# Will this change to a Trainium2 kernel pass its check?

The kernel runs 3 model parts in a row (wan, longf, mobilellm) on the 8 cores of one Trainium2 chip. It is written with Tile and Bass and kept as a source tree under src/, which a build step joins into one file. The check builds it, runs it in the instruction-level simulator with the race detector on, and compares the outputs with a reference. The source before the change passes.

## The change

~~~diff
--- a/src/common/exchange.py
+++ b/src/common/exchange.py
@@ -78,6 +78,10 @@
                 engine.wait_ge(t.line.sent, t.leave)
             engine.clobber_nop([engine.lower_ap(s if _is_ap(s) else s[:]) for s in srcs])
             engine.nop().then_inc(gone, 1)
+    def hello(self, arena):
+        dst, src = arena.next("hello"), arena.next("hello")
+        self.nc.gpsimd.memset(src[:], 0.0)
+        return self.swap("hello", dst, src)
     def swap(self, name, dst, src, line=None):
         return self.post(name, lambda r: [Send(r ^ 1, dst[:], src[:])], [dst], [src], line=line)
     def pair_lines(self, n):
--- a/src/schedule.py
+++ b/src/schedule.py
@@ -20,6 +20,7 @@
 from src.wan import layer as wan
 from src.wan import output as wan_output
 from src.wan import plan as wan_plan
+from src.wan import start as wan_start
 def run(tc, ins, outs, sbuf, psum):
     nc = tc.nc
     stages = wan_plan.STAGES + longf_plan.STAGES + mobilellm_plan.STAGES
@@ -28,6 +29,7 @@
     ctx.net, ctx.tables = Net(tc), Tables(nc)
     holds = [nc.dram_tensor(f"y{i}_hold", shape, BF16) for i, shape in enumerate(([1024, 1536], [640, 768]))]
     with tc.manual_schedule():
+        wan_start.tokens(ctx)
         ctx.rank = nc.partition_id()
         ctx.stream = Stream(tc, arena, wan_plan.loads(ins, ctx.rank) + longf_plan.loads(ins) + mobilellm_plan.loads(ins), "w_up.4")
         ctx.consts = consts.Consts(ctx)
--- a/src/wan/layer.py
+++ b/src/wan/layer.py
@@ -2,31 +2,24 @@
 from src.wan import attention, cross, ffn, ln1, mod, proj, reduce, source, start
 from src.wan.config import HEADS, T
 from src.wan.proj import TURN
-def begin(ctx, clear_first, fetch_more):
-    a = ctx.arena
+def begin(ctx):
     start.inputs(ctx)
     mod.activate(ctx)
-    clear_first(ctx)
-    ctx.stream.ahead(3)
+    ctx.stream.ahead(2)
+    ctx.net.hello(ctx.arena)
     start.vectors(ctx)
-    ctx.stream.ahead(4)
-    start.source_vectors(ctx)
-    start.memory_rows(ctx)
-    ctx.stream.ahead(3)
-    start.more_vectors(ctx)
-    fetch_more()
     ctx.consts.cast()
     mod.condition(ctx)
-    res = [a.next("x0h") for _ in range(2)]
     for t in range(2):
         ln1.stats(ctx, t)
-    ln1.normalize(ctx, 0)
-    drain(mod.own_part(ctx, ["w_mod_a"]))
-    ln1.normalize(ctx, 1)
+    norm, own = [ln1.normalize(ctx, t) for t in range(2)], mod.own_part(ctx, ["w_mod_a"])
+    play((norm[0], 1), (norm[1], 1), (own, None))
+    ctx.stream.hold(ctx.net, ctx.mod_sent[2])
+    ctx.stream.ahead(3)
+    play((norm[0], None), (norm[1], None))
     start.products(ctx)
     drain(mod.land(ctx, 0, ctx.nc.tensor))
     ln1.modulate(ctx)
-    return res
 def after_keys(ctx, res):
     start.rotary(ctx)
     yield
@@ -35,7 +28,7 @@
         yield
     start.source_products(ctx)
     yield
-def keys(ctx):
+def keys(ctx, fetch_more):
     a, nc, vec = ctx.arena, ctx.nc, ctx.vecs["early"]
     sq, sums = a.next("sq"), []
     def done(j, xg):
@@ -45,6 +38,13 @@
     yield from proj.heads(ctx, "w_k", lambda k: a["hT"][:, :, k, :], lambda i: vec.col("g_kn", i), lambda i: a["bg"][:, 6 + i:7 + i],
                           lambda i: vec.col("b_k", i), sq, done)
     t = proj.post_key_sums(ctx, "kstat", sq, "kstat", "kstat_in")
+    ctx.stream.hold(ctx.net, t)
+    ctx.stream.ahead(2)
+    start.memory_rows(ctx)
+    start.source_vectors(ctx)
+    ctx.stream.ahead(3)
+    start.more_vectors(ctx)
+    fetch_more()
     yield
     rk = a.next("rk")
     proj.key_scale(ctx, "kstat", t, "kstat", "kstat_in", rk)
@@ -53,10 +53,11 @@
         nc.vector.tensor_mul(a["k_own"][:, 2 * j:2 * j + 2, :], sums[j][:], wide)
     ctx.k_sent = ctx.net.gather("k", *ctx.k_in, a["k_own"])
     yield
-def values(ctx):
+def values(ctx, clear_first):
     a = ctx.arena
     yield from proj.values(ctx, "w_v", lambda t, k: a["hT"][:, t, k, :], a["v_own"])
     ctx.v_sent = ctx.net.gather("v", *ctx.v_in, a["v_own"])
+    clear_first(ctx)
     yield
 def queries(ctx):
     a, nc, vec = ctx.arena, ctx.nc, ctx.vecs["early"]
@@ -82,8 +83,9 @@
 def run(ctx, clear_first, fetch_more, prepare, half_done):
     a, net, nc = ctx.arena, ctx.net, ctx.nc
     ctx.k_in, ctx.v_in, ctx.sums = [a.next("k_in") for _ in range(3)], [a.next("v_in") for _ in range(3)], {}
-    res = begin(ctx, clear_first, fetch_more)
-    k, v, small = keys(ctx), values(ctx), after_keys(ctx, res)
+    res = [a.next("x0h") for _ in range(2)]
+    begin(ctx)
+    k, v, small = keys(ctx, fetch_more), values(ctx, clear_first), after_keys(ctx, res)
     play((k, 1), (small, 1), (k, HEADS + 1), (small, 1), (v, 2), (k, None), (v, None), (small, 1), (queries(ctx), None), (small, None))
     ctx.stream.hold(net, ctx.arrivals[-1])
     drain(mod.own_part(ctx, ["w_mod_b.0", "w_mod_b.1"]), source_positions(ctx))
--- a/src/wan/ln1.py
+++ b/src/wan/ln1.py
@@ -5,15 +5,17 @@
 from src.wan.mod import mod
 RING = (4, 5, 6, 7)
 def stats(ctx, t):
-    row_stats(ctx, ctx.arena["mv"][:, t, :], ctx.arena["bn"][:, t], ctx.arena["x_rows"][:, t, :], EPS)
+    row_stats(ctx, ctx.arena["mv"][:, t, :], ctx.arena["bn"][:, t], ctx.arena[f"x_rows{t}"][:], EPS)
 def normalize(ctx, t):
     nc, a = ctx.nc, ctx.arena
-    x, n, mv, nT = a["x_rows"], a["n_rows"], a["mv"], a["nT"]
-    nc.vector.tensor_scalar(n[:, t, :], x[:, t, :], mv[:, t, 0:1], mv[:, t, 1:2], op0=ALU.subtract, op1=ALU.mult)
-    rows_to_cols(ctx, RING, n[:, t], KT, lambda k0, m, ps: nc.vector.tensor_copy(nT[:, t, k0:k0 + m, :], ps[:, :, :]), 6)
+    x, n, mv, nT = a[f"x_rows{t}"], a["n_rows"], a["mv"], a["nT"]
+    nc.vector.tensor_scalar(n[:, t, :], x[:], mv[:, t, 0:1], mv[:, t, 1:2], op0=ALU.subtract, op1=ALU.mult)
+    yield
+    rows_to_cols(ctx, RING, n[:, t], KT, lambda k0, m, ps: (nc.scalar.copy if k0 else nc.vector.tensor_copy)(nT[:, t, k0:k0 + m, :], ps[:, :, :]), 6)
+    yield
 def residual(ctx, t, half_res):
     nc = ctx.nc
-    rows_to_cols(ctx, RING, ctx.arena["x_rows"][:, t], KT, lambda k0, m, ps: nc.scalar.mul(half_res[:, k0:k0 + m, :], ps[:, :, :], 0.5), 6)
+    rows_to_cols(ctx, RING, ctx.arena[f"x_rows{t}"], KT, lambda k0, m, ps: nc.scalar.mul(half_res[:, k0:k0 + m, :], ps[:, :, :], 0.5), 6)
 def modulate(ctx):
     nc, a = ctx.nc, ctx.arena
     nT, h, plus = a["nT"], a["hT"], a["mod_plus"]
--- a/src/wan/plan.py
+++ b/src/wan/plan.py
@@ -16,7 +16,7 @@
         Buf("mod_own", (128, 6), F32, s, "w_att", copies=2), Buf("mod_rows", (6, 128), F32, s, "w_att", copies=2),
         Buf("mods_rows", (48, 128), F32, s, "w_att", copies=2), Buf("mods", (128, 72), F32, s, "w_down"),
         Buf("mod_plus", (128, 2, KT), F32, s, "w_up"), Buf("mod_bias", (128, 3, KT), F32, s, "w_down"),
-        Buf("x_rows", (128, 2, 1536), BF16, s, "w_q"), Buf("n_rows", (128, 2, 1536), BF16, s, "w_mod"),
+        *(Buf(f"x_rows{t}", (128, 1536), BF16, s, "w_q") for t in range(2)), Buf("hello", (1, 8), F32, s, "w_kv", copies=2), Buf("n_rows", (128, 2, 1536), BF16, s, "w_mod"),
         Buf("bn", (128, 2, 3, 6), F32, s, s), Buf("mv", (128, 2, 2), F32, s, s),
         Buf("nT", (128, 2, KT, 128), BF16, s, "w_mod"),
         Buf("mem_rows", (128, 2, 1536), BF16, s, "w_mem"), Buf("memT", (128, KT, MEM), BF16, "w_q", "w_mem"),
--- a/src/wan/start.py
+++ b/src/wan/start.py
@@ -3,11 +3,13 @@
 from src.common.vectors import Vectors
 from src.wan.config import KT
 RING = (4, 5, 6, 7)
+def tokens(ctx):
+    for t in range(2):
+        x = ctx.arena[f"x_rows{t}"]
+        fetch(ctx, ctx.nc.sync, f"x{t}", [(x[:], ctx.ins["wan_x"][128 * t:128 * t + 128, :])], [x])
 def inputs(ctx):
     nc, a, ins = ctx.nc, ctx.arena, ctx.ins
     fetch(ctx, nc.scalar, "cond", [(a["cond_rows"][:], ins["wan_cond"].rearrange("o (t p) -> (o t) p", p=128))], [a["cond_rows"]])
-    x = a["x_rows"]
-    fetch(ctx, nc.scalar, "x", [(x[:, t, :], ins["wan_x"][128 * t:128 * t + 128, :]) for t in range(2)], [x])
     ctx.vecs["b_mod"] = Vectors(ctx, "b_", [("b_mod", ins["wan_b_mod"])], nc.scalar)
 def vectors(ctx):
     ctx.vecs["early"] = Vectors(ctx, "e_", [(n, ctx.ins["wan_" + n]) for n in ("b_q", "b_k", "g_qn", "g_kn")], ctx.nc.scalar)
~~~

## Review

Nothing has been printed yet besides the change, which moves fetches, adds a hello swap and splits x_rows into two tiles. Which files and lines of src define the names that the change touches, such as hold, ahead, mod_sent, own_part, x_rows, clear_first and fetch_more?

~~~text
$ grep -rnE 'x_rows|mod_sent|clear_first|fetch_more|def (hold|ahead|own_part|fetch|play|drain|rows_to_cols|row_stats|next|post|swap|gather)\b|"hello"' src
src/wan/layer.py:5:def begin(ctx, clear_first, fetch_more):
src/wan/layer.py:9:    clear_first(ctx)
src/wan/layer.py:17:    fetch_more()
src/wan/layer.py:82:def run(ctx, clear_first, fetch_more, prepare, half_done):
src/wan/layer.py:85:    res = begin(ctx, clear_first, fetch_more)
src/wan/start.py:9:    x = a["x_rows"]
src/wan/plan.py:19:        Buf("x_rows", (128, 2, 1536), BF16, s, "w_q"), Buf("n_rows", (128, 2, 1536), BF16, s, "w_mod"),
src/wan/mod.py:17:def own_part(ctx, slots):
src/wan/mod.py:33:    ctx.mod_sent = n, dst, ctx.net.post(f"mod{n}", lambda r: [Send(q, dst[n * r:n * r + n, :], rows[0:n], 8) for q in range(RANKS)], [dst], [rows])
src/wan/mod.py:36:    nc, a, (n, rows, t) = ctx.nc, ctx.arena, ctx.mod_sent
src/wan/ln1.py:8:    row_stats(ctx, ctx.arena["mv"][:, t, :], ctx.arena["bn"][:, t], ctx.arena["x_rows"][:, t, :], EPS)
src/wan/ln1.py:11:    x, n, mv, nT = a["x_rows"], a["n_rows"], a["mv"], a["nT"]
src/wan/ln1.py:16:    rows_to_cols(ctx, RING, ctx.arena["x_rows"][:, t], KT, lambda k0, m, ps: nc.scalar.mul(half_res[:, k0:k0 + m, :], ps[:, :, :], 0.5), 6)
src/mobilellm/layer.py:13:def clear_first(ctx):
src/schedule.py:35:        rest = wan.run(ctx, lambda c: (longf_qkv.halo_buffers(c), mobilellm.clear_first(c)), lambda: (longf_start.fetches(ctx), mobilellm_start.fetches(ctx)),
src/common/transpose.py:2:def rows_to_cols(ctx, ring, rows, tiles, emit, per_bank=8):
src/common/arena.py:57:    def next(self, name):
src/common/stream.py:27:    def ahead(self, n=1):
src/common/stream.py:34:    def hold(self, net, t):
src/common/order.py:1:def drain(*stages):
src/common/order.py:8:def play(*steps):
src/common/exchange.py:43:    def post(self, name, table, dsts, srcs, after=None, line=None):
src/common/exchange.py:81:    def swap(self, name, dst, src, line=None):
src/common/exchange.py:89:    def gather(self, name, near, far, hop, src):
src/common/fetch.py:1:def fetch(ctx, engine, name, pairs, tiles):
src/common/norms.py:13:def row_stats(ctx, out, scratch, rows, eps):
~~~

The grep gave definition lines for most names: hold and ahead in stream.py, post and swap in exchange.py, own_part in mod.py. How does exchange.py build a transfer, which semaphores does it increment, and which engine does each wait stand on?

~~~text
$ cat -n src/common/exchange.py | sed -n '1,80p'
1	from dataclasses import dataclass
2	from concourse.replica_groups import get_cc_xor_peer_info
3	N_ARMS = 128
4	RANKS = 8
5	@dataclass
6	class Send:
7	    to: int
8	    out: object
9	    src: object
10	    engines: int = 16
11	    def count(self, rank):
12	        return min(self.engines, 16 if (self.to ^ rank) < 4 else 8)
13	@dataclass
14	class Line:
15	    recv: object
16	    sent: object
17	    arrived: int = 0
18	    left: int = 0
19	@dataclass
20	class Transfer:
21	    line: Line
22	    arrive: int
23	    leave: int
24	    dsts: list
25	    srcs: list
26	def _mask(full, n):
27	    bits = [b for b in range(16) if full >> b & 1][:n]
28	    return sum(1 << b for b in bits)
29	class Net:
30	    def __init__(self, tc):
31	        self.tc, self.nc, self.open, self.shared = tc, tc.nc, {}, {}
32	        self.lines, self.turn, self.pairs = 0, 0, [[], []]
33	    def _peer(self, arm, rank, to, n):
34	        p = get_cc_xor_peer_info(arm.logical, rank ^ to, node_id_4=arm.node_id_4)
35	        return dict(pid=p.peer_pid, routing_id=p.peer_routing_id, dma_engine_mask=_mask(p.peer_dma_mask, n))
36	    def local(self, name):
37	        if name not in self.shared:
38	            self.shared[name] = self.tc.alloc_semaphore("net_" + name)
39	        return self.shared[name]
40	    def line(self, name):
41	        self.lines += 1
42	        return Line(*(self.tc.alloc_semaphore(f"{name}{self.lines}_{end}", fresh=True) for end in ("recv", "sent")))
43	    def post(self, name, table, dsts, srcs, after=None, line=None):
44	        nc = self.nc
45	        sends = {r: table(r) for r in range(RANKS)}
46	        arrive = {r: sum(s.count(q) for q in sends for s in sends[q] if s.to == r) for r in range(RANKS)}
47	        leave = {r: sum(s.count(r) for s in sends[r]) for r in range(RANKS)}
48	        line = line or self.line(name)
49	        all_in, all_out = max(arrive.values()), max(leave.values())
50	        line.arrived, line.left = line.arrived + all_in, line.left + all_out
51	        t = Transfer(line, line.arrived, line.left, dsts, srcs)
52	        posted = self.local("posted")
53	        with self.tc.tile_critical(done={(posted, 1): srcs + dsts}):
54	            if after is not None:
55	                nc.gpsimd.wait_ge(after.line.recv, after.arrive)
56	            for arm in nc.gpsimd.switch_core_id(n=N_ARMS):
57	                r = arm.logical % RANKS
58	                for s in sends[r]:
59	                    nc.gpsimd.remote_dma(s.out, s.src, remote_sem=line.recv, local_sem=line.sent, **self._peer(arm, r, s.to, s.count(r)))
60	                for sem, short in ((line.recv, all_in - arrive[r]), (line.sent, all_out - leave[r])):
61	                    if short:
62	                        nc.gpsimd.sem_inc(sem, short)
63	            nc.gpsimd.nop().then_inc(posted, 1)
64	        self.open[name] = t
65	        return t
66	    def land(self, t, engine):
67	        here = self.local(f"here_{engine.engine.name}")
68	        with self.tc.tile_critical(done={(here, 1): t.dsts}):
69	            engine.wait_ge(t.line.recv, t.arrive)
70	            engine.clobber_nop([engine.lower_ap(d if _is_ap(d) else d[:]) for d in t.dsts])
71	            engine.nop().then_inc(here, 1)
72	        t.dsts = []
73	    def retire(self, engine, *names):
74	        ts = [self.open.pop(name) for name in names]
75	        srcs, gone = [s for t in ts for s in t.srcs], self.local(f"gone_{engine.engine.name}")
76	        with self.tc.tile_critical(done={(gone, 1): srcs}):
77	            for t in ts:
78	                engine.wait_ge(t.line.sent, t.leave)
79	            engine.clobber_nop([engine.lower_ap(s if _is_ap(s) else s[:]) for s in srcs])
80	            engine.nop().then_inc(gone, 1)
~~~

exchange.py lines 53 to 63 put each post on the gpsimd engine, line 48 makes new recv and sent semaphores when no line is passed in, and lines 67 to 72 empty t.dsts on landing. How do ahead and hold in stream.py decide which loads are issued and what they wait for?

~~~text
$ cat -n src/common/stream.py | sed -n '1,60p'
1	from src.common.arena import Buf
2	from src.common.types import BF16
3	SLOT = 4608
4	SLOTS, MORE = 10, 3
5	def ring_bufs(stages, more_from):
6	    return [Buf("ring", (128, SLOT), BF16, stages[0], stages[-1], copies=SLOTS), Buf("ring_more", (128, SLOT), BF16, more_from, stages[-1], copies=MORE)]
7	class Load:
8	    def __init__(self, name, *parts):
9	        self.name, self.parts = name, parts
10	    def issue(self, tc, slot, sem):
11	        with tc.tile_critical(done={(sem, 16 * len(self.parts)): [slot]}):
12	            for where, cols, src in self.parts:
13	                dst = view(slot, *where)
14	                tc.nc.sync.dma_start(out=dst if cols is None else dst[:, :, cols], in_=src).then_inc(sem, 16)
15	class Stream:
16	    def __init__(self, tc, arena, loads, grow_at):
17	        self.tc, self.arena, self.loads = tc, arena, list(loads)
18	        self.issued, self.slots = 0, {}
19	        self.sems = [tc.alloc_semaphore(f"ring{i}") for i in range(SLOTS + MORE)]
20	        self.order, turn = [], 0
21	        names = [load.name for load in self.loads]
22	        for n in range(len(names)):
23	            at = n - names.index(grow_at)
24	            joined = at >= 0 and at % (SLOTS + MORE) < MORE
25	            self.order.append(SLOTS + at % (SLOTS + MORE) if joined else turn % SLOTS)
26	            turn += not joined
27	    def ahead(self, n=1):
28	        for _ in range(min(n, len(self.loads) - self.issued)):
29	            load, place = self.loads[self.issued], self.order[self.issued]
30	            slot = self.arena.next("ring" if place < SLOTS else "ring_more")
31	            load.issue(self.tc, slot, self.sems[place])
32	            self.issued += 1
33	            self.slots[load.name] = slot
34	    def hold(self, net, t):
35	        here = net.local("held")
36	        with self.tc.tile_critical(done={(here, 1): []}):
37	            self.tc.nc.sync.wait_ge(t.line.recv, t.arrive)
38	            self.tc.nc.sync.nop().then_inc(here, 1)
39	    def get(self, name, off=0, parts=128, shape=None):
40	        while name not in self.slots:
41	            self.ahead()
42	        return view(self.slots[name], off, parts, shape)
43	def view(slot, off, parts, shape):
44	    n = 1
45	    for d in shape:
46	        n *= d
47	    assert off + n <= SLOT, (off, shape)
48	    flat = slot[0:parts, off:off + n]
49	    return flat if len(shape) == 1 else flat.rearrange("p (a b) -> p a b", a=shape[0])
50	def tall(src, cols):
51	    return src.rearrange("(k p) n -> p k n", p=128)[:, :, cols]
~~~

The exchange.py lines up to 80 showed post, land and retire, and the diff places hello directly after them. How does arena.py place a tile, and which order does next with copies follow?

~~~text
$ cat -n src/common/arena.py | sed -n '1,80p'
1	from dataclasses import dataclass
2	from concourse import mybir
3	BANK = 2048
4	LIMIT = 212_800
5	@dataclass(frozen=True)
6	class Buf:
7	    name: str
8	    shape: tuple
9	    dtype: object
10	    first: str
11	    last: str
12	    copies: int = 1
13	    @property
14	    def slot_bytes(self):
15	        n = 1
16	        for d in self.shape[1:]:
17	            n *= d
18	        return -(-n * mybir.dt.size(self.dtype) // 32) * 32
19	    @property
20	    def bytes(self):
21	        return self.slot_bytes * self.copies
22	def place(bufs, stages):
23	    at = {s: i for i, s in enumerate(stages)}
24	    span = {b.name: (at[b.first], at[b.last]) for b in bufs}
25	    long = lambda b: 1 + span[b.name][1] - span[b.name][0]
26	    for key in (lambda b: -b.bytes * long(b), lambda b: -b.bytes * long(b) ** 2, lambda b: -b.bytes * long(b) ** 0.5,
27	                lambda b: (-long(b), -b.bytes), lambda b: -b.bytes, lambda b: (span[b.name][0], -b.bytes)):
28	        placed, lost = _lowest(sorted(bufs, key=key), span)
29	        if not lost:
30	            return placed
31	    raise AssertionError(f"SBUF plan: no room for {lost}")
32	def _lowest(bufs, span):
33	    placed = {}
34	    for b in bufs:
35	        lo, hi = span[b.name]
36	        assert lo <= hi, b.name
37	        taken = sorted((placed[o.name], placed[o.name] + o.bytes) for o in bufs
38	                       if o.name in placed and span[o.name][0] <= hi and lo <= span[o.name][1])
39	        off = 0
40	        for a, z in taken:
41	            if off + b.bytes <= a:
42	                break
43	            off = max(off, z)
44	        if off + b.bytes > LIMIT:
45	            return placed, b.name
46	        placed[b.name] = off
47	    return placed, None
48	class Arena:
49	    def __init__(self, pool, bufs, stages):
50	        self.pool, self.bufs = pool, {b.name: b for b in bufs}
51	        assert len(self.bufs) == len(bufs), "two buffers of one name"
52	        self.offsets, self.made, self.turn = place(bufs, stages), {}, {}
53	    def __getitem__(self, name):
54	        if name not in self.made:
55	            self.made[name] = self.next(name)
56	        return self.made[name]
57	    def next(self, name):
58	        b = self.bufs[name]
59	        turn = self.turn[name] = self.turn.get(name, -1) + 1
60	        off = self.offsets[name] + b.slot_bytes * (turn % b.copies)
61	        return self.pool.tile(list(b.shape), b.dtype, name=f"{name}_{turn}", offset=off)
62	class Banks:
63	    def __init__(self, pool):
64	        self.pool, self.turn, self.count = pool, {}, 0
65	    def take(self, ring, shape, dtype):
66	        turn = self.turn[ring] = self.turn.get(ring, -1) + 1
67	        self.count += 1
68	        bank = ring[turn % len(ring)]
69	        return self.pool.tile(list(shape), dtype, name=f"ps{self.count}", offset=bank * BANK)
~~~

stream.py shows that the sync engine carries the loads, so a hold blocks later ones; arena.py lines 37 to 46 reuse bytes by declared stage span. Which stages and spans does wan/plan.py give to x_rows and the tiles around it, and what is the order of loads?

~~~text
$ cat -n src/wan/plan.py | sed -n '1,80p'
1	from concourse import bass
2	from src.common.arena import Buf
3	from src.common.stream import Load, tall
4	from src.common.types import BF16, F32
5	from src.wan.config import FF_OWN, KT, MEM, T, UP_TILES
6	STAGES = ["w_start", "w_mod", "w_kv", "w_q", "w_mem", "w_att", "w_cross", "w_ln2", "w_up", "w_down", "w_out"]
7	def bufs():
8	    s = "w_start"
9	    return [
10	        Buf("cond_rows", (12, 128), BF16, s, s), Buf("condT", (128, 12), BF16, s, "w_att"),
11	        Buf("b_vrows", (72, 128), BF16, s, s), Buf("b_vcols", (128, 72), F32, s, "w_att"),
12	        Buf("e_vrows", (24, 128), BF16, s, "w_mod"), Buf("e_vcols", (128, 24), F32, s, "w_q"),
13	        Buf("w_vrows", (96, 128), BF16, s, "w_mem"), Buf("w_vcols", (128, 96), F32, s, "w_down"),
14	        Buf("s_vrows", (8, 128), BF16, s, "w_mem"), Buf("s_vcols", (128, 8), F32, s, "w_mem"),
15	        Buf("bg", (128, 12), F32, s, "w_q"), Buf("gg", (128, 2), F32, s, "w_mem"), Buf("bg_source", (128, 2), F32, s, "w_mem"),
16	        Buf("mod_own", (128, 6), F32, s, "w_att", copies=2), Buf("mod_rows", (6, 128), F32, s, "w_att", copies=2),
17	        Buf("mods_rows", (48, 128), F32, s, "w_att", copies=2), Buf("mods", (128, 72), F32, s, "w_down"),
18	        Buf("mod_plus", (128, 2, KT), F32, s, "w_up"), Buf("mod_bias", (128, 3, KT), F32, s, "w_down"),
19	        Buf("x_rows", (128, 2, 1536), BF16, s, "w_q"), Buf("n_rows", (128, 2, 1536), BF16, s, "w_mod"),
20	        Buf("bn", (128, 2, 3, 6), F32, s, s), Buf("mv", (128, 2, 2), F32, s, s),
21	        Buf("nT", (128, 2, KT, 128), BF16, s, "w_mod"),
22	        Buf("mem_rows", (128, 2, 1536), BF16, s, "w_mem"), Buf("memT", (128, KT, MEM), BF16, "w_q", "w_mem"),
23	        Buf("ck_part", (128, 2, MEM), BF16, "w_mem", "w_att"), Buf("cv_part", (128, 2, 192), BF16, "w_mem", "w_att"),
24	        Buf("ck_sq", (128, 2, MEM), BF16, "w_mem", "w_mem"), Buf("ck_sum", (1, MEM), F32, "w_mem", "w_att"), Buf("ck_sums", (8, MEM), F32, s, "w_att"),
25	        Buf("x0h", (128, KT, 128), BF16, s, "w_cross", copies=2), Buf("x2h", (128, 2, KT, 128), BF16, "w_up", "l_in"),
26	        Buf("hT", (128, 2, KT, 128), BF16, "w_mod", "w_q"),
27	        Buf("cs_rows", (128, 2, 2, 64), BF16, s, "w_kv"), Buf("cs_twice", (128, 2, 2, 128), BF16, s, "w_kv"),
28	        Buf("cosT", (128, T), F32, s, "w_q"), Buf("sinT", (128, T), F32, s, "w_q"),
29	        Buf("xg", (128, 2, T), BF16, "w_kv", "w_q", copies=3), Buf("sq", (128, 6, T), BF16, "w_kv", "w_q"),
30	        Buf("t1", (128, 2, T), F32, "w_kv", "w_q", copies=2), Buf("t3", (128, 2, T), F32, "w_kv", "w_kv", copies=3),
31	        Buf("kstat", (128, T), F32, "w_kv", "w_q"), Buf("kstat_in", (128, T), F32, s, "w_kv"),
32	        Buf("rk", (128, T), F32, "w_kv", "w_att", copies=2),
33	        Buf("qstat", (128, 2), F32, s, "w_down"), Buf("qstat_in", (128, 2), F32, s, "w_down"), Buf("rq", (128, 2), F32, s, "w_down"),
34	        Buf("ck", (128, 6, MEM), BF16, s, "w_ln2"), Buf("cv", (128, 2, 768), BF16, s, "w_ln2"),
35	        Buf("k_own", (128, 6, T), BF16, "w_kv", "w_att"), Buf("k_in", (128, 6, T), BF16, s, "w_att", copies=3),
36	        Buf("v_own", (128, 2, 768), BF16, "w_kv", "w_att"), Buf("v_in", (128, 2, 768), BF16, s, "w_att", copies=3),
37	        Buf("qT", (128, 6, T), BF16, "w_q", "w_att"),
38	        Buf("p", (128, 1024), BF16, "w_att", "w_ln2", copies=3),
39	        Buf("pT", (128, 8, 128), BF16, "w_att", "w_ln2", copies=2),
40	        Buf("st", (128, 8), F32, s, "w_down", copies=6),
41	        Buf("mixT", (128, 6, 128), BF16, "w_att", "w_up", copies=2),
42	        Buf("x1", (128, KT, 128), BF16, "w_att", "w_ln2", copies=2), Buf("x2", (128, KT, 128), BF16, "w_cross", "w_up", copies=2),
43	        Buf("part", (128, 4, 128), BF16, "w_att", "l_qkv", copies=6),
44	        Buf("in_o", (128, 4, 128), BF16, "w_q", "w_cross", copies=6),
45	        Buf("in_co", (128, 4, 128), BF16, "w_att", "w_up", copies=6),
46	        Buf("in_down", (128, 4, 128), BF16, "w_ln2", "l_qkv", copies=6),
47	        Buf("cqT", (128, 6, 128), BF16, "w_att", "w_ln2", copies=2), Buf("csq", (128, 6, 128), BF16, "w_att", "w_cross", copies=1),
48	        Buf("cstat", (128, 1), F32, s, "w_down", copies=2), Buf("cstat_in", (128, 1), F32, s, "w_down", copies=2),
49	        Buf("rc", (128, 1), F32, s, "w_down", copies=2),
50	        Buf("mean", (128, 128), F32, "w_ln2", "w_up", copies=2), Buf("rstd", (128, 128), F32, "w_ln2", "w_up", copies=2),
51	        Buf("sq2", (128, KT, 128), BF16, "w_ln2", "w_up"),
52	        Buf("h2T", (128, KT, 128), BF16, "w_ln2", "w_up", copies=2),
53	        Buf("hid", (128, UP_TILES, T), BF16, "w_up", "w_down"),
54	        Buf("x3T", (128, KT, T), BF16, "w_down", "l_qkv"), Buf("x3b", (128, 8, 6, 32), BF16, "w_down", "l_att"),
55	        Buf("y_rows", (128, 2, 1536), BF16, "w_out", "m_out"),
56	    ]
57	def loads(ins, rank):
58	    out = [Load("w_mod_a", ((0, 128, (12, 384)), None, tall(ins["wan_w_mod"], bass.ds(rank * 384, 384))))]
59	    def tall12(w, c, n=384):
60	        out.append(Load(f"{w}.{c}", ((0, 128, (12, n)), None, tall(ins["wan_" + w], slice(384 * c, 384 * c + n)))))
61	    for w in ("w_k", "w_v", "w_q"):
62	        for c in range(2):
63	            tall12(w, c)
64	    for c in range(2):
65	        at = bass.ds(rank * 768 + 3072 + 384 * c, 384)
66	        out.append(Load(f"w_mod_b.{c}", ((0, 128, (12, 384)), None, tall(ins["wan_w_mod"], at))))
67	    out.append(Load("w_ckv", ((0, 128, (12, 192)), None, tall(ins["wan_w_ck"], slice(0, 192))),
68	                    ((12 * 192, 128, (12, 192)), None, tall(ins["wan_w_cv"], slice(0, 192)))))
69	    for w in ("w_o", "w_cq", "w_co"):
70	        for c in range(2):
71	            if w == "w_cq":
72	                tall12(w, c)
73	            else:
74	                out.append(Load(f"{w}.{c}", ((0, 128, (6, 768)), None, tall(ins["wan_" + w], slice(768 * c, 768 * c + 768)))))
75	    for c in range(6):
76	        tall12("w_up", c, min(384, FF_OWN - 384 * c))
77	    down = ins["wan_w_down"]
78	    for c in range(6):
79	        cols = slice(256 * c, 256 * c + 256)
80	        out.append(Load(f"w_down.{c}", ((0, 128, (17, 256)), None, tall(down[0:17 * 128, :], cols)),
~~~

The diff changes mod_sent[2] into the argument of a hold on sync. In wan/mod.py, when is mod_sent set by own_part, does each yield stand before or after the post, and which engines do the work?

~~~text
$ cat -n src/wan/mod.py | sed -n '1,75p'
1	from src.common.matmul import accumulate
2	from src.common.tables import SILU
3	from src.common.types import ACT, ALU, BF16, F32
4	from src.common.exchange import RANKS, Send
5	from src.wan.config import KT
6	RING = (4, 5, 6, 7)
7	def condition(ctx):
8	    nc, a = ctx.nc, ctx.arena
9	    ps = ctx.banks.take(RING, (128, 12), BF16)
10	    nc.tensor.transpose(ps[:], a["cond_rows"][:], ctx.consts.ident[:12, :12])
11	    nc.vector.tensor_copy(a["condT"][:], ps[:])
12	    ctx.vecs["b_mod"].turn(RING)
13	def activate(ctx):
14	    rows = ctx.arena["cond_rows"]
15	    ctx.tables.use(SILU)
16	    ctx.nc.scalar.activation(rows[:], rows[:], ACT.Silu)
17	def own_part(ctx, slots):
18	    nc, a, n = ctx.nc, ctx.arena, 3 * len(slots)
19	    cond, ps, own, rows = a["condT"], ctx.banks.take((0,), (128, n), F32), a.next("mod_own"), a.next("mod_rows")
20	    for c, slot in enumerate(slots):
21	        w = ctx.stream.get(slot, shape=(12, 384))
22	        for j in range(3):
23	            accumulate(nc, ps[:, 3 * c + j:3 * c + j + 1],
24	                       [(w[:, k, 128 * j:128 * j + 128], cond[:, k:k + 1]) for k in range(KT)])
25	    yield
26	    nc.vector.tensor_copy(own[:, 0:n], ps[:])
27	    yield
28	    ps = ctx.banks.take((0,), (n, 128), F32)
29	    nc.tensor.transpose(ps[:], own[:, 0:n], ctx.consts.exact[:])
30	    yield
31	    nc.vector.tensor_copy(rows[0:n], ps[:])
32	    dst = a.next("mods_rows")
33	    ctx.mod_sent = n, dst, ctx.net.post(f"mod{n}", lambda r: [Send(q, dst[n * r:n * r + n, :], rows[0:n], 8) for q in range(RANKS)], [dst], [rows])
34	    yield
35	def land(ctx, at, engine):
36	    nc, a, (n, rows, t) = ctx.nc, ctx.arena, ctx.mod_sent
37	    ctx.net.land(t, engine)
38	    ps = ctx.banks.take((0,), (128, RANKS * n), F32)
39	    nc.tensor.transpose(ps[:], rows[0:RANKS * n], ctx.consts.exact[:RANKS * n, :RANKS * n])
40	    yield
41	    nc.vector.tensor_add(a["mods"][:, at:at + RANKS * n], ps[:], ctx.vecs["b_mod"].col("b_mod", at, RANKS * n))
42	    i = 0 if at == 0 else 1
43	    nc.vector.tensor_scalar(a["mod_plus"][:, i, :], mod(ctx, 3 * i + 1, 0, KT), 1.0, None, op0=ALU.add)
44	    ctx.net.retire(nc.vector, f"mod{n}")
45	    yield
46	def biases(ctx):
47	    nc, a, vec = ctx.nc, ctx.arena, ctx.vecs["wan"]
48	    for i, (k, b) in enumerate(((2, "b_o"), (5, "b_down"))):
49	        nc.vector.scalar_tensor_tensor(a["mod_bias"][:, i, :], mod(ctx, k, 0, KT), 0.5, vec.col(b, 0, KT), op0=ALU.mult, op1=ALU.mult)
50	    nc.vector.tensor_scalar(a["mod_bias"][:, 2, :], vec.col("b_co", 0, KT), 0.5, None, op0=ALU.mult)
51	def mod(ctx, i, k=0, n=1):
52	    a = 12 * i + k
53	    return ctx.arena["mods"][:, a:a + n]
~~~

The diff calls tokens before partition_id is read. What does schedule.py do in order around that line, and what is initialised before the fetch runs?

~~~text
$ cat -n src/schedule.py | sed -n '1,70p'
1	from src.common import consts
2	from src.common.arena import Arena, Banks
3	from src.common.context import Ctx
4	from src.common.exchange import Net
5	from src.common.order import chain
6	from src.common.rank0 import store
7	from src.common.stream import Stream, ring_bufs
8	from src.common.tables import Tables
9	from src.common.types import BF16
10	from src.longf import handover as longf_handover
11	from src.longf import layer as longf
12	from src.longf import output as longf_output
13	from src.longf import plan as longf_plan
14	from src.longf import qkv as longf_qkv
15	from src.longf import start as longf_start
16	from src.mobilellm import handover as mobilellm_handover
17	from src.mobilellm import layer as mobilellm
18	from src.mobilellm import plan as mobilellm_plan
19	from src.mobilellm import start as mobilellm_start
20	from src.wan import layer as wan
21	from src.wan import output as wan_output
22	from src.wan import plan as wan_plan
23	def run(tc, ins, outs, sbuf, psum):
24	    nc = tc.nc
25	    stages = wan_plan.STAGES + longf_plan.STAGES + mobilellm_plan.STAGES
26	    arena = Arena(sbuf, [*ring_bufs(stages, "w_cross"), *consts.bufs(stages), *wan_plan.bufs(), *longf_plan.bufs(stages[0]), *mobilellm_plan.bufs(stages[0])], stages)
27	    ctx = Ctx(nc, tc, ins, outs, arena, Banks(psum))
28	    ctx.net, ctx.tables = Net(tc), Tables(nc)
29	    holds = [nc.dram_tensor(f"y{i}_hold", shape, BF16) for i, shape in enumerate(([1024, 1536], [640, 768]))]
30	    with tc.manual_schedule():
31	        ctx.rank = nc.partition_id()
32	        ctx.stream = Stream(tc, arena, wan_plan.loads(ins, ctx.rank) + longf_plan.loads(ins) + mobilellm_plan.loads(ins), "w_up.4")
33	        ctx.consts = consts.Consts(ctx)
34	        handed = []
35	        rest = wan.run(ctx, lambda c: (longf_qkv.halo_buffers(c), mobilellm.clear_first(c)), lambda: (longf_start.fetches(ctx), mobilellm_start.fetches(ctx)),
36	                chain(longf.prepare(ctx), mobilellm.prepare(ctx)), lambda: handed.append(longf_handover.send(ctx)))
37	        mobilellm.clear_shares(ctx)
38	        longf.run(ctx, handed[0], chain(rest, wan_output.rows(ctx)), lambda: handed.append(mobilellm_handover.send_columns(ctx)))
39	        longf_output.rows(ctx)
40	        rows = mobilellm_handover.send_rows(ctx)
41	        h = mobilellm_handover.columns(ctx, handed[1])
42	        held = wan_output.send(ctx, holds[0]), longf_output.send(ctx, holds[1])
43	        def stores():
44	            ctx.stream.ahead(99)
45	            for i, t in enumerate(held):
46	                ctx.net.land(t, nc.sync)
47	                store(ctx, outs[i][:, :], holds[i][:, :])
48	        mobilellm.run(ctx, h, rows, stores)
49	        mobilellm.store_rows(ctx)
50	    ctx.net.retire(nc.sync, *list(ctx.net.open))
~~~

How do the documentation pages describe tile_critical, a pool tile at a fixed offset, the reuse of its bytes and the fate of the older tile, which decides whether the hello tiles may be touched at the end?

~~~text
$ grep -rnE 'tile_critical|offset=|clobber_nop|manual_schedule|overlap' docs
(library or docs, not printed)
~~~

schedule.py line 50 takes what is left open; the documentation grep pointed to 02-tile.md lines 48 to 128. Which waits does a tile with an offset get, and what may an older overlapped tile still do?

~~~text
$ cat -n docs/trainium-docs/programming-models/02-tile.md | sed -n '44,92p'
(library or docs, not printed)
~~~

By 02-tile.md line 48, the first write to a tile with an offset waits until the tiles written there before it are no longer used. Which lines of src call retire, and does any of them take a transfer other than by its own name?

~~~text
$ grep -rnE 'retire\(' src
src/wan/proj.py:44:    ctx.net.retire(nc.vector, name)
src/wan/proj.py:57:    ctx.net.retire(nc.vector, name)
src/wan/layer.py:80:    ctx.net.retire(ctx.nc.vector, "source")
src/wan/layer.py:106:    net.retire(nc.tensor, "k_near", "k_far", "k_hop", "v_near", "v_far", "v_hop")
src/wan/mod.py:44:    ctx.net.retire(nc.vector, f"mod{n}")
src/mobilellm/layer.py:46:    net.retire(nc.tensor, "m_in", "m_rows")
src/mobilellm/layer.py:48:    net.retire(nc.tensor, "m_kv")
src/schedule.py:50:    ctx.net.retire(nc.sync, *list(ctx.net.open))
src/common/exchange.py:73:    def retire(self, engine, *names):
src/common/residual.py:19:            net.retire(ctx.nc.vector, *(f"{name}.{i}" for i in range(chunks)))
src/longf/layer.py:28:    net.retire(nc.tensor, "l_in", "l_k", "l_v")
src/longf/sublayer.py:26:    net.retire(nc.vector, name)
~~~

The retire grep gave the complete list of twelve lines and none names hello, so schedule.py line 50 is its first retirement. The deadlock question turns on how Tile orders an old tile's late use. Where does the library release a tile, or report a deadlock between a tile allocation and a later use?

~~~text
$ grep -rnE 'Deadlock detected|overlapping tile|use after release|released tile|def release\b|overlap_kill|offset tile' lib/concourse
(library or docs, not printed)
~~~

Placement by arena.py lines 22 to 46 likely puts hello inside memT's bytes (plan.py line 22, from w_q), under p as well. The library grep pointed to tile_scheduler.py lines 131 and 145. Does the scheduler call a tile slot waiting on a later use a deadlock?

~~~text
$ cat -n lib/concourse/tile_scheduler.py | sed -n '90,160p'
(library or docs, not printed)
~~~

tile_scheduler.py lines 119 to 146 raise a deadlock when something is parked for good, unless the hook they call first raises, and add the slot waits if there are any; 02-tile.md line 48 carries the rule on the first write to a tile with an offset. Does the changed kernel stop in the build because hello's bytes wait for the final retirement?

## Verdict

1. The change moves sync loads behind two holds, moves clears, splits x_rows, and adds a hello swap that is never landed or retired by name. The twelve retire lines printed show schedule.py line 50 alone takes it, at the end of the kernel.
2. That retirement (exchange.py lines 76 to 80) uses hello's source tile with clobber_nop, though plan.py declares it dead after w_kv.
3. A first-fit by arena.py lines 22 to 46 by hand, not printed, likely puts hello within memT (w_q to w_mem), later p and x2h, because the space below is full in w_start to w_kv.
4. By 02-tile.md line 48 memT's first write waits for hello's last use, which is behind later work on sync at the end of the kernel and depends on memT. This cycle weighs most, so the build likely refuses it.
5. If the destination's bytes are reused, no landing stands between the peer's write and the later tile's; this stays open as a race.
6. hold on mod_sent follows the post (mod.py line 33), with w_mod_a loaded before it. The kstat hold follows its post; w_k and w_v come before it.

Forecast: deadlock.

## The check

~~~text
tile_stack_wan_longf_mobilellm.py: 49 modules, 1956 lines
E   concourse.bass_interp.DeadlockException: Deadlock detected!
E   Tile memT_0_5622 (needed by I-5630, InstTensorCopy from src/wan/start.py:49) is waiting for a slot of tag 'offset=165120 bytes=6144 bufs=1 align_bytes=32' of pool 'arena' (bufs=1); live tiles on the bytes of that tag's free slots: hello_1_165.
E   If tiles on the same bytes must be live at the same time, give one of them other bytes, for example with offset= or a larger ring window.
Core 0 deadlocked waiting for tile slot memT_0_5622 (space=SB, bytes=786432, tag=Some("offset=165120 bytes=6144 bufs=1 align_bytes=32_arena_95")) in I-5630
(cores stuck: [0]; every core's waits and its program are in check.log)
1 failed
~~~

## Finding the cause

The result answers yes: memT waits in the build for a slot held by hello_1, at offset 165120 as likely placed. What does check.log print about hello_1 and about the instruction still using it?

~~~text
$ grep -rnE 'hello|exchange.py:(7[0-9]|8[0-9])|schedule.py:5[0-9]' check.log
204:Core 0, ins I-26784, InstRemoteWaitInc from src/common/exchange.py:76 deadlocked waiting for instruction I-9452, InstTensorTensor from src/wan/proj.py:56 to complete in instruction I-26784
205:Core 0, ins I-26785, InstNoOp from src/common/exchange.py:76 deadlocked waiting for instruction I-26781, InstNoOp from src/common/exchange.py:68 to start in instruction I-26785
206:Core 0, ins I-26785, InstNoOp from src/common/exchange.py:76 deadlocked waiting for instruction I-26776, InstNoOp from src/common/exchange.py:53 to start in instruction I-26785
207:Core 0, ins I-26785, InstNoOp from src/common/exchange.py:76 deadlocked waiting for instruction I-26784, InstRemoteWaitInc from src/common/exchange.py:76 to start in instruction I-26785
208:Core 0, ins I-9454, BassTileCriticalSection from src/common/exchange.py:76 deadlocked waiting for instruction I-26784, InstRemoteWaitInc from src/common/exchange.py:76 to start in instruction I-9454
209:Core 0, ins I-9454, BassTileCriticalSection from src/common/exchange.py:76 deadlocked waiting for instruction I-26785, InstNoOp from src/common/exchange.py:76 to start in instruction I-9454
210:Core 0, ins I-9458, InstRemoteWaitInc from src/common/exchange.py:76 deadlocked waiting for instruction I-26784, InstRemoteWaitInc from src/common/exchange.py:76 to complete in instruction I-9458
211:Core 0, ins I-9458, InstRemoteWaitInc from src/common/exchange.py:76 deadlocked waiting for instruction I-9454, BassTileCriticalSection from src/common/exchange.py:76 to start in instruction I-9458
212:Core 0, ins I-26786, InstNoOp from src/common/exchange.py:76 deadlocked waiting for instruction I-9454, BassTileCriticalSection from src/common/exchange.py:76 to start in instruction I-26786
213:Core 0, ins I-26786, InstNoOp from src/common/exchange.py:76 deadlocked waiting for instruction I-9458, InstRemoteWaitInc from src/common/exchange.py:76 to start in instruction I-26786
214:Core 0, ins I-26787, InstRemoteWaitInc from src/common/exchange.py:76 deadlocked waiting for instruction I-9458, InstRemoteWaitInc from src/common/exchange.py:76 to complete in instruction I-26787
215:Core 0, ins I-26787, InstRemoteWaitInc from src/common/exchange.py:76 deadlocked waiting for instruction I-26786, InstNoOp from src/common/exchange.py:76 to start in instruction I-26787
224:Core 0, ins I-26790, InstNoOp from src/common/exchange.py:68 deadlocked waiting for instruction I-26786, InstNoOp from src/common/exchange.py:76 to start in instruction I-26790
237:Core 0, ins I-26795, InstNoOp from src/common/exchange.py:68 deadlocked waiting for instruction I-26786, InstNoOp from src/common/exchange.py:76 to start in instruction I-26795
248:Core 0, ins I-26800, InstNoOp from src/common/exchange.py:68 deadlocked waiting for instruction I-26786, InstNoOp from src/common/exchange.py:76 to start in instruction I-26800
[cut]
~~~

The printed part of check.log names waits at exchange.py lines 76, 68 and 53, and no hello tile. The cure needs a place that lands and retires hello before memT, and proj.py lines 42 to 44 do both for kstat. Which engine and order do key_scale and post_key_sums use?

~~~text
$ cat -n src/wan/proj.py | sed -n '28,66p'
28	    nc.vector.tensor_mul(t1[:], xg[:], cos)
29	    ps = ctx.banks.take(TURN, (128, 2, T), F32)
30	    for j in range(2):
31	        nc.tensor.matmul(ps[:, j, :], ctx.consts.turn[:], xg[:, j, :], start=True, stop=True)
32	    nc.vector.tensor_mul(t2[:], ps[:], sin)
33	    emit(t1, t2)
34	def post_key_sums(ctx, name, sq, stat, stat_in):
35	    nc, a = ctx.nc, ctx.arena
36	    ps = ctx.banks.take(ACC, (128, T), F32)
37	    column_sums(ctx, ps[:], [sq[:, i, :] for i in range(HEADS)])
38	    nc.scalar.copy(a[stat][:], ps[:])
39	    return ctx.net.swap(name, a[stat_in], a[stat])
40	def key_scale(ctx, name, t, stat, stat_in, out):
41	    nc, a = ctx.nc, ctx.arena
42	    ctx.net.land(t, nc.vector)
43	    nc.vector.tensor_add(out[:], a[stat][:], a[stat_in][:])
44	    ctx.net.retire(nc.vector, name)
45	    rsqrt(ctx, out[:], out[:], D, EPS)
46	def row_sums(ctx, ring, name, sq, stat, stat_in, tokens):
47	    nc = ctx.nc
48	    ps = ctx.banks.take(ring, (128, len(tokens)), F32)
49	    for j, tok in enumerate(tokens):
50	        accumulate(nc, ps[:, j:j + 1], [(sq[:, i, tok], ctx.consts.ones[:, 0:1]) for i in range(HEADS)])
51	    nc.vector.tensor_copy(stat[:], ps[:])
52	    return ctx.net.swap(name, stat_in, stat)
53	def query_scale(ctx, name, t, stat, stat_in, out):
54	    nc = ctx.nc
55	    ctx.net.land(t, nc.vector)
56	    nc.vector.tensor_add(out[:], stat[:], stat_in[:])
57	    ctx.net.retire(nc.vector, name)
58	    rsqrt(ctx, out[:], out[:], D, EPS, factor=SCALE)
59	def values(ctx, weight, src, out):
60	    nc = ctx.nc
61	    for c in range(2):
62	        w = ctx.stream.get(f"{weight}.{c}", shape=(12, 384))
63	        for t in range(2):
64	            ps = ctx.banks.take(ACC, (128, 384), F32)
65	            accumulate(nc, ps[:], [(src(t, k), w[:, k, :]) for k in range(KT)])
66	            nc.scalar.copy(out[:, t, 384 * c:384 * c + 384], ps[:])
~~~

The patch lands in keys of the changed layer.py. How do the lines of keys read now, around the kstat hold and key_scale?

~~~text
$ cat -n src/wan/layer.py | sed -n '1,62p'
1	from src.common.order import drain, play
2	from src.wan import attention, cross, ffn, ln1, mod, proj, reduce, source, start
3	from src.wan.config import HEADS, T
4	from src.wan.proj import TURN
5	def begin(ctx):
6	    start.inputs(ctx)
7	    mod.activate(ctx)
8	    ctx.stream.ahead(2)
9	    ctx.net.hello(ctx.arena)
10	    start.vectors(ctx)
11	    ctx.consts.cast()
12	    mod.condition(ctx)
13	    for t in range(2):
14	        ln1.stats(ctx, t)
15	    norm, own = [ln1.normalize(ctx, t) for t in range(2)], mod.own_part(ctx, ["w_mod_a"])
16	    play((norm[0], 1), (norm[1], 1), (own, None))
17	    ctx.stream.hold(ctx.net, ctx.mod_sent[2])
18	    ctx.stream.ahead(3)
19	    play((norm[0], None), (norm[1], None))
20	    start.products(ctx)
21	    drain(mod.land(ctx, 0, ctx.nc.tensor))
22	    ln1.modulate(ctx)
23	def after_keys(ctx, res):
24	    start.rotary(ctx)
25	    yield
26	    for t in range(2):
27	        ln1.residual(ctx, t, res[t])
28	        yield
29	    start.source_products(ctx)
30	    yield
31	def keys(ctx, fetch_more):
32	    a, nc, vec = ctx.arena, ctx.nc, ctx.vecs["early"]
33	    sq, sums = a.next("sq"), []
34	    def done(j, xg):
35	        t3 = a.next("t3")
36	        proj.rope(ctx, xg, lambda t1, t2: nc.vector.tensor_add(t3[:], t1[:], t2[:]))
37	        sums.append(t3)
38	    yield from proj.heads(ctx, "w_k", lambda k: a["hT"][:, :, k, :], lambda i: vec.col("g_kn", i), lambda i: a["bg"][:, 6 + i:7 + i],
39	                          lambda i: vec.col("b_k", i), sq, done)
40	    t = proj.post_key_sums(ctx, "kstat", sq, "kstat", "kstat_in")
41	    ctx.stream.hold(ctx.net, t)
42	    ctx.stream.ahead(2)
43	    start.memory_rows(ctx)
44	    start.source_vectors(ctx)
45	    ctx.stream.ahead(3)
46	    start.more_vectors(ctx)
47	    fetch_more()
48	    yield
49	    rk = a.next("rk")
50	    proj.key_scale(ctx, "kstat", t, "kstat", "kstat_in", rk)
51	    wide = rk[:].unsqueeze(1).broadcast_to([128, 2, T])
52	    for j in range(3):
53	        nc.vector.tensor_mul(a["k_own"][:, 2 * j:2 * j + 2, :], sums[j][:], wide)
54	    ctx.k_sent = ctx.net.gather("k", *ctx.k_in, a["k_own"])
55	    yield
56	def values(ctx, clear_first):
57	    a = ctx.arena
58	    yield from proj.values(ctx, "w_v", lambda t, k: a["hT"][:, t, k, :], a["v_own"])
59	    ctx.v_sent = ctx.net.gather("v", *ctx.v_in, a["v_own"])
60	    clear_first(ctx)
61	    yield
62	def queries(ctx):
~~~

check.log lists a wait for proj.py line 56 but no line naming hello in the printed part; proj.py lines 42 to 44 land and retire kstat on vector before memT exists. The changed layer.py shows line 54 as a fitting place. Does landing and retiring hello there free memT's bytes?

The build stops because tile memT_0, written first at src/wan/start.py line 49, waits for its bytes at offset 165120, on which hello_1 is still live. The change's Net.hello in exchange.py takes hello_0 as destination and hello_1 as source, and layer.py line 9 drops the transfer it returns. No retire line names hello, so schedule.py line 52 retires it after all layers, and retire uses the source again with clobber_nop. Buf hello is declared only to w_kv, so arena.py places memT, which starts at w_q, on the same bytes. memT must wait for the final retirement, which stands behind work that needs memT. The destination also has no landing, and the printed lines show nothing else that orders the peer's write before memT's write.

~~~diff
--- a/src/wan/layer.py
+++ b/src/wan/layer.py
@@ -52,6 +52,8 @@
     for j in range(3):
         nc.vector.tensor_mul(a["k_own"][:, 2 * j:2 * j + 2, :], sums[j][:], wide)
     ctx.k_sent = ctx.net.gather("k", *ctx.k_in, a["k_own"])
+    ctx.net.land(ctx.net.open["hello"], nc.vector)
+    ctx.net.retire(nc.vector, "hello")
     yield
 def values(ctx, clear_first):
     a = ctx.arena
~~~

The build likely passes the memT slot, since the landing and the retirement on vector end both hello tiles within w_kv, before memT is written. The run then likely matches the reference without a race, because recv and sent are both waited for.

~~~text
tile_stack_wan_longf_mobilellm.py: 49 modules, 1958 lines
E   concourse.bass_interp.WorkerRaceCondition: Worker process crashed during simulation: 5 (exit code 1), 6 (exit code 1)
E   Worker 5 raised bass_rust.RaceCondition: Multi-core race on l_k_in_1_3432: prior op issued by core 4, current op issued by core 6 (detected on core 4)
E   WRITE(l_k_in_1_3432) without proper synchronization with prior op WRITE(l_k_in_1_3432) which is core 4 Pool instruction #13, but this WRITE is only synchronized with core 4 Pool instructions through #11.
E   Prior Instruction I-3436 :  PL Memset out=[dt.bfloat16@l_k_in_1_3432_set:[[480, 128], [1, 480]]] mode=Const constant=0  layer=timed_kernel
E   Current Instruction I-17749 :  PL RemoteDMAHostgenTriggerAnt out=[dt.bfloat16@l_k_in_1_3432_set:[[480, 128], [1, 480]]] in=[dt.bfloat16@l_k_0_17421_set:[[480, 128], [1, 480]]] local_sem_update=SyncUpdate(sync_type='semaphore', id=186, ant_name='l_k25_sent', update_mode='sem-add-imm', update_value=8, update_reg=None) dma_engine_masks=[255] alu_ops=[0] n_srcs=[1] n_dsts=[1] dst_core_ids=[2] dst_routing_ids=[0] dst_write_sems=[185] dst_write_sem_names=['l_k25_recv'] src_core_ids=[256] src_read_sems=[256] src_read_sem_names=['']  layer=timed_kernel
E   Prior WRITE AP: PhysicalAccessPattern(ap=[[480, 128], [1, 480]], offset=0, dtype=dt.bfloat16, dynamic_ap_info=None, memref='l_k_in_1_3432', memsetref='l_k_in_1_3432_set', shape_register=None, bass_ap=None)
E   Current WRITE AP: PhysicalAccessPattern(ap=[[480, 128], [1, 480]], offset=0, dtype=dt.bfloat16, dynamic_ap_info=None, memref='l_k_in_1_3432', memsetref='l_k_in_1_3432_set', shape_register=None, bass_ap=None)
E   Shadow view of prior WRITE:481
E   Shadow view of current WRITE:481
E   Prior Instruction Traceback:
E     File "test_sim_stack_wan_longf_mobilellm.py", line 1161, in test_tile_stack_wan_longf_mobilellm
E       _rtest()
E     File "test_sim_stack_wan_longf_mobilellm.py", line 867, in test_tile_stack_wan_longf_mobilellm
E       _ret = tile_stack_wan_longf_mobilellm_kernel(tc, ins, outs)
E     File "src/main.py:11, in tile_stack_wan_longf_mobilellm_kernel
E       schedule__run(tc, ins, outs, sbuf, psum)
E     File "src/schedule.py:37, in schedule__run
E       rest = wan_layer__run(ctx, lambda c: (longf_qkv__halo_buffers(c), mobilellm_layer__clear_first(c)), lambda: (longf_start__fetches(ctx), mobilellm_start__fetches(ctx)),
E     File "src/wan/layer.py:91, in wan_layer__run
E       common_order__play((k, 1), (small, 1), (k, wan_config__HEADS + 1), (small, 1), (v, 2), (k, None), (v, None), (small, 1), (wan_layer__queries(ctx), None), (small, None))
E     File "src/common/order.py:11, in common_order__play
E       common_order__drain(stage)
E     File "src/common/order.py:3, in common_order__drain
E       for _ in s:
E     File "src/wan/layer.py:62, in wan_layer__values
E       clear_first(ctx)
E     File "src/schedule.py:37, in <lambda>
E       rest = wan_layer__run(ctx, lambda c: (longf_qkv__halo_buffers(c), mobilellm_layer__clear_first(c)), lambda: (longf_start__fetches(ctx), mobilellm_start__fetches(ctx)),
E     File "src/longf/qkv.py:10, in longf_qkv__halo_buffers
E       nc.gpsimd.memset(t[:], 0.0)
E   Current Instruction Traceback:
E     File "test_sim_stack_wan_longf_mobilellm.py", line 1161, in test_tile_stack_wan_longf_mobilellm
E       _rtest()
E     File "test_sim_stack_wan_longf_mobilellm.py", line 867, in test_tile_stack_wan_longf_mobilellm
E       _ret = tile_stack_wan_longf_mobilellm_kernel(tc, ins, outs)
E     File "src/main.py:11, in tile_stack_wan_longf_mobilellm_kernel
E       schedule__run(tc, ins, outs, sbuf, psum)
E     File "src/schedule.py:40, in schedule__run
E       longf_layer__run(ctx, handed[0], common_order__chain(rest, wan_output__rows(ctx)), lambda: handed.append(mobilellm_handover__send_columns(ctx)))
E     File "src/longf/layer.py:17, in longf_layer__run
...
E       return ctx.net.post(name, table, list(dst), [own])
E     File "src/common/exchange.py:59, in post
E       nc.gpsimd.remote_dma(s.out, s.src, remote_sem=line.recv, local_sem=line.sent, **self._peer(arm, r, s.to, s.count(r)))
E   (The other workers' errors are in this exception's `raised`, and on stderr.)
1 failed
~~~

The build and the early run now pass hello; the run stops at a race between the memset of l_k_in_1 on Pool and core 6's later l_k write, synchronized only through Pool instruction 11. Which tiles do the reports name?

~~~text
$ grep -rnE 'raised .*Race|without proper synchronization|^E? *(Prior|Current) Instruction I-' check.log
174:E   Worker 5 raised bass_rust.RaceCondition: Multi-core race on l_k_in_1_3432: prior op issued by core 4, current op issued by core 6 (detected on core 4)
175:E   WRITE(l_k_in_1_3432) without proper synchronization with prior op WRITE(l_k_in_1_3432) which is core 4 Pool instruction #13, but this WRITE is only synchronized with core 4 Pool instructions through #11.
177:E   Prior Instruction I-3436 :  PL Memset out=[dt.bfloat16@l_k_in_1_3432_set:[[480, 128], [1, 480]]] mode=Const constant=0  layer=timed_kernel
178:E   Current Instruction I-17749 :  PL RemoteDMAHostgenTriggerAnt out=[dt.bfloat16@l_k_in_1_3432_set:[[480, 128], [1, 480]]] in=[dt.bfloat16@l_k_0_17421_set:[[480, 128], [1, 480]]] local_sem_update=SyncUpdate(sync_type='semaphore', id=186, ant_name='l_k25_sent', update_mode='sem-add-imm', update_value=8, update_reg=
~~~

The report printed names the tiles in conflict. The order that carried the clears before the change likely came from later gpsimd work whose result another engine reads. Which lines of src put ordinary work on gpsimd?

~~~text
$ grep -rnE gpsimd src
src/wan/start.py:37:        nc.gpsimd.tensor_copy(dup, rows[:, i].unsqueeze(3).broadcast_to([128, 2, 64, 2]))
src/mobilellm/layer.py:10:    ctx.nc.gpsimd.memset(ctx.arena["m_q"][:], 0.0)
src/mobilellm/layer.py:11:    ctx.nc.gpsimd.memset(ctx.arena["m_kv"][:], 0.0)
src/mobilellm/layer.py:16:        ctx.nc.gpsimd.memset(t[:], 0.0)
src/mobilellm/layer.py:18:    ctx.nc.gpsimd.memset(ctx.arena["m_both"][:], 0.0)
src/mobilellm/start.py:20:    nc.gpsimd.memset(m[:], 0.0)
src/mobilellm/start.py:21:    nc.gpsimd.affine_select(m[:, 0:T], m[:, 0:T], pattern=[[-1, T]], compare_op=ALU.is_ge, fill=FAR, base=0, channel_multiplier=1)
src/common/consts.py:28:        nc.gpsimd.memset(self.ones[:], 1.0)
src/common/consts.py:29:        nc.gpsimd.memset(self.exact_ones[:], 1.0)
src/common/consts.py:39:            self.nc.gpsimd.memset(self.values[:, at:at + 1], x)
src/common/exchange.py:55:                nc.gpsimd.wait_ge(after.line.recv, after.arrive)
src/common/exchange.py:56:            for arm in nc.gpsimd.switch_core_id(n=N_ARMS):
src/common/exchange.py:59:                    nc.gpsimd.remote_dma(s.out, s.src, remote_sem=line.recv, local_sem=line.sent, **self._peer(arm, r, s.to, s.count(r)))
src/common/exchange.py:62:                        nc.gpsimd.sem_inc(sem, short)
src/common/exchange.py:63:            nc.gpsimd.nop().then_inc(posted, 1)
src/common/exchange.py:83:        self.nc.gpsimd.memset(src[:], 0.0)
src/longf/layer.py:8:    ctx.nc.gpsimd.memset(ctx.arena["l_q"][:], 0.0)
src/longf/start.py:17:    nc.gpsimd.memset(m[:], 0.0)
src/longf/start.py:20:        nc.gpsimd.affine_select(m[:, t, :], m[:, t, :], pattern=[[1, WINDOW]], compare_op=ALU.is_ge, fill=FAR, base=-lead, channel_multiplier=-1)
src/longf/start.py:21:        nc.gpsimd.affine_select(m[:, t, :], m[:, t, :], pattern=[[-1, WINDOW]], compare_op=ALU.is_ge, fill=FAR, base=lead + 2 * REACH, channel_multiplier=1)
src/longf/sublayer.py:10:    ctx.nc.gpsimd.tensor_add(z[:], x, wide(ctx.vecs["longf"].col(bias, 0, KT), TILE))
src/longf/sublayer.py:25:    nc.gpsimd.tensor_add(z[:], z[:], recv[:])
src/longf/qkv.py:10:        nc.gpsimd.memset(t[:], 0.0)
~~~

check.log gives the same l_k_in_1 report again, between cores 4 and 6, Pool instruction 13 against 11. The gpsimd grep shows a tensor_copy at start.py line 37, likely the rotary copy that transposes after it read; it likely stood behind the clears before the change. Does putting the clears ahead of it, behind the first mod post, restore the order?

The race detector names the memset of l_k_in_1 at src/longf/qkv.py line 10, Pool instruction 13 on core 4, against core 6's remote write of the same tile; that write is ordered only behind Pool instructions through 11. Before the change clear_first ran in begin, ahead of start.rotary, whose gpsimd copy (start.py line 37 in the grep) is read by the transposes after it; that wait likely covered the earlier memsets and passed on through the later exchanges. The change put clear_first behind the v gather in values, after rotary, and the report shows that nothing before the l_k send carries that memset to core 6.

~~~diff
--- a/src/wan/layer.py
+++ b/src/wan/layer.py
@@ -2,7 +2,7 @@
 from src.wan import attention, cross, ffn, ln1, mod, proj, reduce, source, start
 from src.wan.config import HEADS, T
 from src.wan.proj import TURN
-def begin(ctx):
+def begin(ctx, clear_first):
     start.inputs(ctx)
     mod.activate(ctx)
     ctx.stream.ahead(2)
@@ -14,6 +14,7 @@
         ln1.stats(ctx, t)
     norm, own = [ln1.normalize(ctx, t) for t in range(2)], mod.own_part(ctx, ["w_mod_a"])
     play((norm[0], 1), (norm[1], 1), (own, None))
+    clear_first(ctx)
     ctx.stream.hold(ctx.net, ctx.mod_sent[2])
     ctx.stream.ahead(3)
     play((norm[0], None), (norm[1], None))
@@ -55,11 +56,10 @@
     ctx.net.land(ctx.net.open["hello"], nc.vector)
     ctx.net.retire(nc.vector, "hello")
     yield
-def values(ctx, clear_first):
+def values(ctx):
     a = ctx.arena
     yield from proj.values(ctx, "w_v", lambda t, k: a["hT"][:, t, k, :], a["v_own"])
     ctx.v_sent = ctx.net.gather("v", *ctx.v_in, a["v_own"])
-    clear_first(ctx)
     yield
 def queries(ctx):
     a, nc, vec = ctx.arena, ctx.nc, ctx.vecs["early"]
@@ -86,8 +86,8 @@
     a, net, nc = ctx.arena, ctx.net, ctx.nc
     ctx.k_in, ctx.v_in, ctx.sums = [a.next("k_in") for _ in range(3)], [a.next("v_in") for _ in range(3)], {}
     res = [a.next("x0h") for _ in range(2)]
-    begin(ctx)
-    k, v, small = keys(ctx, fetch_more), values(ctx, clear_first), after_keys(ctx, res)
+    begin(ctx, clear_first)
+    k, v, small = keys(ctx, fetch_more), values(ctx), after_keys(ctx, res)
     play((k, 1), (small, 1), (k, HEADS + 1), (small, 1), (v, 2), (k, None), (v, None), (small, 1), (queries(ctx), None), (small, None))
     ctx.stream.hold(net, ctx.arrivals[-1])
     drain(mod.own_part(ctx, ["w_mod_b.0", "w_mod_b.1"]), source_positions(ctx))
~~~

The race on l_k_in_1 likely goes, since the clears again stand ahead of the rotary copies that another engine waits for, while the first mod post stays ahead of the clears. The check then likely passes; a further race at a later tile remains possible.

~~~text
tile_stack_wan_longf_mobilellm.py: 49 modules, 1958 lines
Relative error of output 0 in the simulator: 4.532e-03
Relative error of output 1 in the simulator: 6.809e-03
Relative error of output 2 in the simulator: 7.194e-03
1 passed
~~~

The fix was run again with one part left out at a time (lines of the changed kernel):
- src/wan/layer.py:5: needed; without it: E   TypeError: wan_layer__begin() takes 1 positional argument but 2 were given
- src/wan/layer.py:17: needed; without it: E   AttributeError: 'common_context__Ctx' object has no attribute 'l_k_in'. Did you mean: 'k_in'?
- src/wan/layer.py:55: needed; without it: E   concourse.bass_interp.DeadlockException: Deadlock detected!
- src/wan/layer.py:56: needed; without it: E   TypeError: wan_layer__values() missing 1 required positional argument: 'clear_first'
- src/wan/layer.py:60: needed; without it: E   NameError: name 'clear_first' is not defined
- src/wan/layer.py:87: needed; without it: E   TypeError: wan_layer__begin() missing 1 required positional argument: 'clear_first'

## Why

Net.hello's swap was neither landed nor retired by name, so its source hello_1 stayed in use until schedule.py's final retirement, while its declared span let memT share its bytes. The build stopped with memT_0 waiting for them. Landing and retiring hello in keys removed this deadlock, and leaving both calls out brought a deadlock back; the runs do not separate the two.

The first try slipped in expecting no race because hello's recv and sent were waited for: the clears still stood behind the v gather, and core 6's write to l_k_in_1 was synchronized only through Pool instruction 11, while the memset was 13. Moving clear_first into begin passed; which wait carries that order is not isolated.

In these runs the kernel failed with the clears behind the v gather, first also with memT waiting for bytes held until the final retirement; the versions that passed had neither.

Read before the verdict: src/common/exchange.py:1-80, src/common/stream.py:1-60, src/common/arena.py:1-80, src/wan/plan.py:1-80, src/wan/mod.py:1-75, src/schedule.py:1-70, docs/trainium-docs/programming-models/02-tile.md:44-92, lib/concourse/tile_scheduler.py:90-160.
